# Will this change to a Trainium2 kernel pass its check?

The kernel runs 3 model parts in a row (nemotron, olmoe, olmo) on the 8 cores of one Trainium2 chip. It is written with Tile and Bass and kept as a source tree under src/, which a build step joins into one file. The check builds it, runs it in the instruction-level simulator with the race detector on, and compares the outputs with a reference. The source before the change passes.

## The change

~~~diff
--- a/src/common/arena.py
+++ b/src/common/arena.py
@@ -1,10 +1,12 @@
 from src.common.base import SIZE
+from src.common.stages import ORDER
 KB = 1024
 BANK = 2 * KB
 CONST = (0, 15 * KB)
 SCRATCH = (15 * KB, 8 * KB)
 ACTS = (23 * KB, 36 * KB)
 WEIGHTS = (59 * KB, 148 * KB)
+LENT = (23 * KB + 19200, 32768 - 19200, "OLMO_QKV")
 def width(shape, dtype):
     n = SIZE[dtype]
     for d in shape[1:]:
@@ -14,7 +16,8 @@
     def __init__(self, tc, sbuf, psum):
         self.tc, self.sbuf, self.psum = tc, sbuf, psum
         self.next_const, self.next_scratch = CONST[0], SCRATCH[0]
-        self.held = [(WEIGHTS[0], WEIGHTS[0] + WEIGHTS[1], -1)]
+        lent, size, stage = LENT
+        self.held = [(lent, lent + size, ORDER[stage]), (WEIGHTS[0], sum(WEIGHTS), -1)]
     def const(self, name, shape, dtype):
         at = self.next_const
         self.next_const += width(shape, dtype)
@@ -31,11 +34,11 @@
     def weight(self, name, shape, dtype, last, done):
         size, best = width(shape, dtype), None
         for i, (start, _, _) in enumerate(self.held):
-            j, free = i, -1
-            while j < len(self.held) and self.held[j][0] < start + size:
-                free = max(free, self.held[j][2])
+            j, end, free = i, start, -1
+            while j < len(self.held) and self.held[j][0] == end < start + size:
+                end, free = self.held[j][1], max(free, self.held[j][2])
                 j += 1
-            if self.held[j - 1][1] >= start + size and (best is None or free < best[0]):
+            if end >= start + size and (best is None or free < best[0]):
                 best = (free, start, i, j)
         free, start, i, j = best
         if free > done:
--- a/src/common/stages.py
+++ b/src/common/stages.py
@@ -3,6 +3,6 @@
 for _e in range(3):
     _NAMES += [f"MOE_GATE{_e + 1}", f"MOE_DOWN{_e}", f"MOE_UP{_e + 1}"]
 _NAMES += ["MOE_DOWN3"]
-_NAMES += ["OLMO_QKV", "OLMO_KEYS", "OLMO_VALUES", "OLMO_O", "OLMO_UP", "OLMO_DOWN"]
+_NAMES += ["OLMO_QKV", *(f"OLMO_{what}{i}" for what in ("KEYS", "VALUES") for i in range(4)), "OLMO_O", "OLMO_UP", "OLMO_DOWN"]
 ORDER = {name: i for i, name in enumerate(_NAMES)}
 
--- a/src/olmo/cache.py
+++ b/src/olmo/cache.py
@@ -7,7 +7,7 @@
 def loads(k, name, last):
     src = k.ins["olmo_" + name].rearrange("b h (s i) e -> (h s) b (i e)", i=BLOCKS)
     for i in range(PIECES):
-        k.stream.add(f"o_{name}{i}", src[:, i * N : (i + 1) * N, :], last)
+        k.stream.add(f"o_{name}{i}", src[:, i * N : (i + 1) * N, :], f"{last}{i}")
 def turn_keys(k, piece):
     nc, t, steps, banks = k.nc, k.stream[f"o_k_past{piece}"], [], [k.arena.bank(f"o_kt{piece}_{n}", [P, 2, BLOCKS * P], BF16, n) for n in range(4)]
     for n, i in enumerate(range(0, N, 2)):
--- a/src/olmo/layer.py
+++ b/src/olmo/layer.py
@@ -4,7 +4,7 @@
 from src.common.matmul import warm
 from src.olmo import attend, cache, final, mlp, oproj, plan, qkv
 from src.olmo.config import B, CHUNKS, HEADS, OWN, ROWS
-BESIDE_ATTENTION = "o_w_up1"
+BESIDE_ATTENTION = "o_w_up0"
 class State:
     pass
 def loads(k):
@@ -38,13 +38,14 @@
     attend.clear(k, s)
     for i in range(cache.PIECES):
         attend.scores(k, s, i)
-    k.stream.fill("OLMO_KEYS", BESIDE_ATTENTION)
+        k.stream.fill(f"OLMO_KEYS{i}", BESIDE_ATTENTION)
     attend.head_norms(k, s)
     attend.turn_scores(k, s)
     attend.softmax(k, s)
     attend.turn_probs(k, s)
     for i in range(cache.PIECES):
         attend.mix(k, s, i)
+        k.stream.fill(f"OLMO_VALUES{i}", BESIDE_ATTENTION)
     attend.send(k, s)
     warm(k, 60, 7)
     oproj.project(k, s)
--- a/src/olmo/plan.py
+++ b/src/olmo/plan.py
@@ -2,6 +2,6 @@
 PROBS, PROBS_BF, PROBS_T, NEW, MIX, PAY, RSTD = 5120, 7168, 8192, 3072, 3456, 3648, 3840
 X2, X2_BF, SILU, HID, SEND = 9216, 12288, 13824, 14592, 15360
 SQUARE2, GAINED, OWN = 16896, 17088, 17472
-MIX_ALL, Y_ALL, RECV, LAST = 23424, 24960, 26624, 28160
-ROWS, OUT = 29696, 19328
+MIX_ALL, Y_ALL, RECV, LAST = 34304, 17664, 5120, 6656
+ROWS, OUT = 13824, 9216
 
~~~

## Review

The change lends bytes from 23 KB + 19200 of the activation region to streamed weights, splits the OLMO_KEYS and OLMO_VALUES stages into four each, and moves tiles in src/olmo/plan.py. Which files make up src/?

~~~text
$ wc -l src/*
    1 src/NAME
  206 src/build.py
   48 src/common/arena.py
   10 src/common/base.py
   50 src/common/consts.py
   33 src/common/exchange.py
   25 src/common/kernel.py
   17 src/common/matmul.py
   24 src/common/norms.py
   33 src/common/pipeline.py
   34 src/common/rope.py
    5 src/common/softmax.py
    7 src/common/stages.py
   31 src/common/stream.py
    8 src/main.py
   57 src/nemotron/attend.py
   13 src/nemotron/config.py
   28 src/nemotron/down.py
   65 src/nemotron/layer.py
   46 src/nemotron/ln.py
   65 src/nemotron/oproj.py
   15 src/nemotron/output.py
   16 src/nemotron/plan.py
   42 src/nemotron/qkv.py
   48 src/nemotron/up.py
   68 src/olmo/attend.py
   22 src/olmo/cache.py
   14 src/olmo/config.py
   35 src/olmo/final.py
   66 src/olmo/layer.py
   35 src/olmo/mlp.py
   38 src/olmo/oproj.py
    6 src/olmo/plan.py
   44 src/olmo/qkv.py
   35 src/olmoe/attend.py
   39 src/olmoe/combine.py
   14 src/olmoe/config.py
   37 src/olmoe/experts.py
   95 src/olmoe/layer.py
   50 src/olmoe/oproj.py
   12 src/olmoe/plan.py
   60 src/olmoe/qkv.py
   40 src/schedule.py
 1637 total
~~~

The change moves calls to k.stream.fill in src/olmo/layer.py. In what order does the olmo layer run its stages, and where does each fill stand?

~~~text
$ cat -n src/olmo/layer.py | sed -n '1,80p'
1	from src.common.base import BF16, F32, P
2	from src.common.consts import Vectors, rotation, rows
3	from src.common.kernel import EXP_LN, SILU
4	from src.common.matmul import warm
5	from src.olmo import attend, cache, final, mlp, oproj, plan, qkv
6	from src.olmo.config import B, CHUNKS, HEADS, OWN, ROWS
7	BESIDE_ATTENTION = "o_w_up1"
8	class State:
9	    pass
10	def loads(k):
11	    qkv.loads(k)
12	    cache.loads(k, "k_past", "OLMO_KEYS")
13	    cache.loads(k, "v_past", "OLMO_VALUES")
14	    oproj.loads(k)
15	    mlp.loads(k)
16	def start(k):
17	    s = State()
18	    s.vec = Vectors(k, "o", [(n, rows(k.ins["olmo_" + n])) for n in ("g_qn", "g_kn", "g_a2", "g_m2")])
19	    s.angle_rows = qkv.angles(k)
20	    s.every = k.arena.const("o_every", [8, 2 * B], F32)
21	    s.turn = rotation(k, "o_turn", P // 2)
22	    return s
23	def prepare(k, s):
24	    s.vec.make(6)
25	    qkv.angle_columns(k, s)
26	def run(k, s, x, before, finish_before, store_rows):
27	    act, const = k.arena.act, k.arena.const
28	    s.x = x[:].rearrange("p r (j b) -> p j r b", j=OWN)
29	    s.every2 = const("o_every2", [8, B], F32)
30	    s.mix_all, s.y_all = act("o_mixg", [P, 8, HEADS * B], BF16, plan.MIX_ALL), act("o_yall", [P, 8, OWN * B], BF16, plan.Y_ALL)
31	    qkv.project(k, s)
32	    k.exchange.end()
33	    k.exchange.begin([before.out_all, s.mix_all, s.y_all, s.every2], 4)
34	    k.stream.fill("OLMO_QKV", BESIDE_ATTENTION)
35	    finish_before()
36	    before.send(k)
37	    attend.own_scores(k, s)
38	    attend.clear(k, s)
39	    for i in range(cache.PIECES):
40	        attend.scores(k, s, i)
41	    k.stream.fill("OLMO_KEYS", BESIDE_ATTENTION)
42	    attend.head_norms(k, s)
43	    attend.turn_scores(k, s)
44	    attend.softmax(k, s)
45	    attend.turn_probs(k, s)
46	    for i in range(cache.PIECES):
47	        attend.mix(k, s, i)
48	    attend.send(k, s)
49	    warm(k, 60, 7)
50	    oproj.project(k, s)
51	    warm(k, 60, 7)
52	    k.stream.hold(s.arrived)
53	    k.stream.fill("OLMO_O")
54	    store_rows()
55	    oproj.residual(k, s)
56	    k.exchange.end()
57	    s.recv, s.last = act("o_recv", [P, 8, CHUNKS * ROWS], BF16, plan.RECV), act("o_last", [P, 8, CHUNKS * ROWS], BF16, plan.LAST)
58	    k.exchange.begin([s.recv, s.last], 2)
59	    k.tables(SILU)
60	    mlp.hidden(k, s)
61	    k.tables(EXP_LN)
62	    mlp.down(k, s)
63	    warm(k, 20, 1)
64	    final.finish(k, s)
65	    k.exchange.end()
66	    final.output(k, s)
~~~

The earlier layers also use the activation region. Which plan numbers does src/olmoe/plan.py give?

~~~text
$ grep -rnE '[A-Z0-9_]+ = |^B|^P' src/olmoe/plan.py
1:SQUARE, GAINED = (3072, 0), (16224, 26624)
2:QK, TURN_TEMP, QR, V = 12288, 13312, 14336, 15360
3:KEY_ROW, SCORES = 15872, (16384, 16896)
4:PROBS, PROBS_BF, PROBS_T, MIX = (17408, 17920), (18432, 18688), (18944, 2048), (2304, 2560)
5:SEND_O, RECV_O, X2_ALL = (26624, 28672), (30720, 32768), (5120, 7168)
6:X2, PAY, X_OWN = 34816, (35840, 36096), 36352
7:RSTD, GATES = 9216, 9728
8:GATE, SILU, UPPED, HID = (12288, 14336), (16384, 17408), (26624, 28672), (30720, 31744)
9:SEND, RECV = (19328, 20864), (0, 1536)
10:Y = (34304, 34496)
11:Y_ALL = 32768
12:OWN_ROWS, OUT = 4096, 4608
~~~

The new plan puts MIX_ALL at 34304, which src/olmoe/plan.py line 10 also gives to Y, and Y_ALL at 17664, inside PROBS. Hazards so far: bytes shared with olmoe tiles that live on, remote writes into moved receive tiles, stream bytes over live activations. The olmoe combine stage likely leaves its last tiles to the start of olmo. Which tiles does it read and write, and at what offsets?

~~~text
$ cat -n src/olmoe/combine.py | sed -n '1,39p'
1	from src.common.base import ALU, BF16, F32, P
2	from src.common.exchange import GATHER, SCATTER
3	from src.common.matmul import accumulate
4	from src.olmoe import plan
5	from src.olmoe.config import OWN, T
6	NEXT = 48
7	PARTS = ((0, NEXT), (NEXT, T))
8	def collect(k, s, part, bank):
9	    (t0, t1), nc = PARTS[part], k.nc
10	    j, r = bank // 2, bank % 2 * 4
11	    dst = s.send[part][:, r : r + 4, j * (t1 - t0) : (j + 1) * (t1 - t0)]
12	    (nc.scalar.copy if bank % 2 else nc.vector.tensor_copy)(out=dst, in_=s.sums[bank][:, :, t0:t1])
13	def buffers(k, s):
14	    w, act = [OWN * (t1 - t0) for t0, t1 in PARTS], k.arena.act
15	    s.send = [act(f"e_send{n}", [P, 8, w[n]], BF16, plan.SEND[n]) for n in range(2)]
16	    s.recv = [act(f"e_recv{n}", [P, 8, w[n]], BF16, plan.RECV[n]) for n in range(2)]
17	    s.y_all = act("e_yall", [P, 8, w[0]], BF16, plan.Y_ALL)
18	def scatter(k, s, part):
19	    k.exchange.send(s.recv[part][:], s.send[part][:], SCATTER)
20	def fold(k, s, part):
21	    t0, t1 = PARTS[part]
22	    ps, y = k.arena.bank(f"e_fold{part}", [P, OWN, t1 - t0], F32, 4 + part), k.arena.act(f"e_yo{part}", [P, OWN, t1 - t0], BF16, plan.Y[part])
23	    accumulate(k.nc, ps[:].rearrange("p m t -> p (m t)"), [(k.consts.ident[:], s.recv[part][:, r, :]) for r in range(8)])
24	    k.nc.vector.tensor_tensor(out=y[:], in0=ps[:], in1=s.x2[:, :, t0:t1], op=ALU.add)
25	    s.y.append(y)
26	    if part == 0:
27	        s.arrived = k.exchange.send(s.y_all[:], y[:].rearrange("p m t -> p (m t)"), GATHER)
28	def rows(k, s):
29	    nc, act = k.nc, k.arena.act
30	    own, ps = act("e_own16", [P, OWN, T], BF16, plan.OWN_ROWS), k.arena.bank("e_out", [T, OWN, P], BF16, 7)
31	    for y, (t0, t1) in zip(s.y, PARTS):
32	        nc.scalar.copy(out=own[:, :, t0:t1], in_=y[:])
33	    for m in range(OWN):
34	        nc.tensor.transpose(ps[:, m, :], own[:, m, :], k.consts.ident[:])
35	    s.out = act("e_rows", [T, OWN * P], BF16, plan.OUT)
36	    nc.scalar.copy(out=s.out[:], in_=ps[:].rearrange("p m f -> p (m f)"))
37	def send(k, s):
38	    rows = s.out_all[:, :].rearrange("t (j r f) -> r t j f", r=8, j=OWN)
39	    k.exchange.to_first(s.out_all[:, :], lambda r: [(rows[r], s.out[:])])
~~~

Receive tiles are written by other cores. What orders such a write with the earlier uses of the same bytes?

~~~text
$ cat -n src/common/exchange.py | sed -n '1,33p'
1	from concourse.mybir import EngineType
2	from concourse.replica_groups import get_cc_xor_peer_info
3	from src.common.base import CORES
4	GROUP = [list(range(CORES))]
5	GATHER = "R p c -> S p R c"
6	GATHER_SUMS = "R p c -> S (R p) c"
7	SCATTER = "R p S c -> S p R c"
8	class Exchange:
9	    def __init__(self, k):
10	        self.k, self.tc, self.guard, self.round, self.free = k, k.tc, None, None, []
11	    def begin(self, tiles, sends):
12	        self.guard = self.tc.collective(replica_groups=GROUP, shared_outs=[t[tuple(slice(None) for _ in t.shape)] for t in tiles], sems=sends)
13	        self.round = self.guard.__enter__()
14	        self.free = list(self.round.sems)
15	    def end(self):
16	        self.guard.__exit__(None, None, None)
17	    def send(self, into, source, pattern):
18	        sem = self.free.pop(0)
19	        how = {"rearrange": pattern} if pattern == SCATTER else {"repeat": pattern}
20	        return self.round.wait_inc(sem, self.round.remote_dma_broadcast_einops(into, source, remote_sem=sem, **how), acquire=[into])
21	    def to_first(self, whole, parts):
22	        sem = self.free.pop(0)
23	        for arm in self.tc.SwitchCoreId([EngineType.Pool]):
24	            rank = arm.logical % CORES
25	            peers = [get_cc_xor_peer_info(arm.logical - rank + r, r, node_id_4=int(arm) // 128) for r in range(CORES)]
26	            for into, source in parts(rank):
27	                if rank:
28	                    to = peers[rank]
29	                    self.round.remote_dma(into, source, remote_sem=sem, pid=to.peer_pid, routing_id=to.peer_routing_id, dma_engine_mask=to.peer_dma_mask)
30	                else:
31	                    self.k.nc.gpsimd.dma_start(out=into, in_=source)
32	            if not rank:
33	                self.round.wait_inc(sem, len(parts(0)) * sum(p.peer_dma_mask.bit_count() for p in peers[1:]), acquire=[whole])
~~~

src/olmo/layer.py line 30 allocates mix_all at 34304 before line 35 runs finish_before, and src/olmoe/combine.py line 32 reads y, placed at plan.Y = (34304, 34496). Does olmoe.finish call combine.rows?

~~~text
$ cat -n src/olmoe/layer.py | sed -n '80,95p'
80	    for b in range(4):
81	        experts.down(k, s, EXPERTS - 1, b)
82	        combine.collect(k, s, 0, b)
83	    combine.scatter(k, s, 0)
84	    k.stream.fill(f"MOE_DOWN{EXPERTS - 1}")
85	    for b in range(4):
86	        combine.collect(k, s, 1, b)
87	    combine.scatter(k, s, 1)
88	    turn_keys(0)
89	    turn_keys(1)
90	    combine.fold(k, s, 0)
91	    turn_keys(2)
92	    turn_keys(3)
93	def finish(k, s):
94	    combine.fold(k, s, 1)
95	    combine.rows(k, s)
~~~

How the library treats a new tile at an explicit offset over a still used one decides this hazard. Where does the library handle overlapping offsets and releases?

~~~text
$ grep -rnE 'overlap|released|use.after' docs
(library or docs, not printed)
~~~

src/olmoe/layer.py lines 93 to 95 run fold part 1 and rows inside finish; they read x2 (plan 34816) and y (34304), which the new mix_all, 8 * 2 * 48 * 2 = 1536 bytes from 34304, covers. The docs grep pointed to 02-tile.md line 48. What does it say of overlapping offsets?

~~~text
$ cat -n docs/trainium-docs/programming-models/02-tile.md | sed -n '44,72p'
(library or docs, not printed)
~~~

The second unknown is what the collective does to its shared_outs when it begins. Where does lib/concourse define and use it?

~~~text
$ grep -rnE shared_outs lib/concourse
(library or docs, not printed)
~~~

02-tile.md line 48 says a tile's first write waits for the last use of earlier written tiles on its bytes. y1 (34496) would be written after the collective opens with mix_all over it. The lib grep pointed to tile.py lines 2329 to 2528. Does opening the collective touch shared_outs as a write?

~~~text
$ cat -n lib/concourse/tile.py | sed -n '2425,2500p'
(library or docs, not printed)
~~~

The place of x2 is still taken from the plan. Where does src/olmoe/oproj.py put s.x2 and with what shape?

~~~text
$ cat -n src/olmoe/oproj.py | sed -n '10,50p'
10	def residual(k, s):
11	    s.x_own = k.arena.act("e_xown", [P, OWN, T], BF16, plan.X_OWN)
12	    k.nc.vector.tensor_copy(out=s.x_own[:], in_=s.x[:, :, k.ds(k.pid_vector, 1), :].rearrange("p j r t -> p j (r t)"))
13	def project(k, s):
14	    w = k.stream["e_wo"]
15	    for j in range(OWN):
16	        send, steps = k.arena.act(f"e_sendo{j}", [P, 8, T], BF16, plan.SEND_O[j]), []
17	        for b in range(2):
18	            ps, engine = k.arena.bank(f"e_o{j}{b}", [P, 4, T], F32, 4 + 2 * j + b), k.nc.scalar if b else k.nc.vector
19	            column = lambda i: slice((j * 8 + b * 4 + i) * P, (j * 8 + b * 4 + i + 1) * P)
20	            matmuls = [how for i in range(4) for how in sum_of(ps[:, i, :], [(w[:, h, column(i)], s.mix[h][:]) for h in range(HEADS)], i == 0)]
21	            steps.append((ps, matmuls, engine, lambda b=b, ps=ps, put=copy(engine), send=send: put(out=send[:, b * 4 : b * 4 + 4, :], in_=ps[:])))
22	        k.pipeline.run(steps, [w, *s.mix, send])
23	        s.arrived = k.exchange.send(s.recv_o[j][:], send[:], SCATTER)
24	def fold(k, s):
25	    nc, act, bank, const = k.nc, k.arena.act, k.arena.bank, k.arena.scratch
26	    s.x2, square = act("e_x2", [P, OWN, T], F32, plan.X2), const("e_x2q", [P, OWN, T], BF16)
27	    for j in range(OWN):
28	        ps, pay, g = bank(f"e_x2ps{j}", [P, T], F32, j), act(f"e_pay{j}", [P, T], BF16, plan.PAY[j]), s.vec["g_m"][:, j : j + 1]
29	        accumulate(nc, ps[:], [(k.consts.ident[:], s.recv_o[j][:, r, :]) for r in range(8)] + [(k.consts.ident[:], s.x_own[:, j, :])])
30	        nc.vector.tensor_scalar(out=pay[:], in0=ps[:], scalar1=g, scalar2=None, op0=ALU.mult)
31	        s.arrived = k.exchange.send(s.x2_all[j][:], pay[:], GATHER)
32	        nc.scalar.activation(out=square[:, j, :], in_=ps[:], func=ACT.Square)
33	        nc.vector.tensor_copy(out=s.x2[:, j, :], in_=ps[:])
34	    sums, own = bank("e_sums2", [1, T], F32, 2), const("e_own2", [1, T], F32)
35	    row_sums(k, sums[:], [square[:, j, :] for j in range(OWN)])
36	    nc.vector.tensor_copy(out=own[:], in_=sums[:])
37	    k.exchange.send(s.every2[:], own[:], GATHER_SUMS)
38	def second_norm(k, s):
39	    nc, act, bank, const = k.nc, k.arena.act, k.arena.bank, k.arena.scratch
40	    total, gates = const("e_total2", [T, 1], F32), const("e_gates32", [T, EXPERTS], F32)
41	    over_cores(k, total, s.every2, bank("e_totps", [T, 1], F32, 5))
42	    rsqrt(k, total[:], total[:], 1.0 / D, EPS)
43	    nc.vector.tensor_scalar(out=gates[:], in0=s.gates[:], scalar1=total[:], scalar2=None, op0=ALU.mult)
44	    row, rows = bank("e_row2", [P, T], F32, 6), bank("e_rows2", [P, EXPERTS, T], F32, 7)
45	    spread(k, row[:], total[:], T)
46	    for e in range(EXPERTS):
47	        spread(k, rows[:, e, :], gates[:, e : e + 1], T)
48	    s.rstd_row, s.gate_rows = act("e_rstdrow", [P, T], F32, plan.RSTD), act("e_gaterows", [P, EXPERTS, T], F32, plan.GATES)
49	    nc.vector.tensor_copy(out=s.rstd_row[:], in_=row[:])
50	    nc.scalar.copy(out=s.gate_rows[:], in_=rows[:])
~~~

tile.py line 2487 gives shared_aps as release= to the first barrier signal, unless the group is an HBM sibling pair; src/olmoe/oproj.py line 26 puts x2 (2 * 128 * 4 = 1024 bytes) at 34816. Open question: does a released range count as a write of the tile? What do lines 76 to 100 of 02-tile.md say about a released tile and its claim on the bytes?

~~~text
$ cat -n docs/trainium-docs/programming-models/02-tile.md | sed -n '74,100p'
(library or docs, not printed)
~~~

The lines read do not say outright that release at a signal claims the tile, though 02-tile.md line 87 counts other cores' writes as users of a tile and has the signal that allows them list the tile, in its release= (or synchronizes= of remote_sem_update) or in the collective's shared_outs. That claim is likely. Question for the check: does the build find the cycle between the opening of the collective, x2 and y1?

## Verdict

1. The change moves MIX_ALL to 34304, lends 19200 to 32768 to the stream and splits the cache stages.
2. mix_all is 8 * 2 * 48 * 2 = 1536 bytes, 34304 to 35840 (src/olmo/layer.py line 30). It covers y0 (34304), y1 (34496) and x2 (34816, 1024 bytes; src/olmoe/plan.py lines 6 and 10). Before, it lay at 23424, clear of these.
3. src/olmo/layer.py line 33 opens the collective with mix_all in shared_outs; tile.py line 2487 passes it as release to the signal. Line 35 then runs finish_before.
4. There src/olmoe/combine.py line 24 reads x2 and writes y1, and line 32 reads y0. By 02-tile.md line 48 a first write waits for the last use of earlier written tiles on its bytes. If the release claims mix_all (likely), the signal waits for the x2 read of line 24, while that same instruction's write of y1 waits for mix_all's last use, which comes after the signal. This cycle weighs most: deadlock.
5. Y_ALL, 17664 + 1536 = 19200, ends where the lent range starts, and the old olmoe PROBS there is earlier.
6. RECV 5120 and LAST 6656 to 8192 cover PROBS and PROBS_BF, up to PROBS_T at 8192; the signal of src/olmo/layer.py line 58 should follow their uses by the same release rule.
7. Still open: olmoe tiles in the lent bytes; weighed as less likely to fire.

Forecast: deadlock.

## The check

~~~text
tile_stack_nemotron_olmoe_olmo.py: 41 modules, 1477 lines
E   concourse.bass_interp.DeadlockException: Deadlock detected!
E   Tile o_w_gate1_5685 (needed by I-7644, InstRemoteWaitInc from src/common/stream.py:21) is waiting for a slot of tag 'offset=175104 bytes=16384 bufs=1 align_bytes=32' of pool 'plan' (bufs=1); live tiles on the bytes of that tag's free slots: o_k_past0_4081.
E   Tile o_mixg_4903 (needed by I-5026, InstRemoteDMABroadcastHostgenTriggerAnt from src/common/exchange.py:13) is waiting for a slot of tag 'offset=57856 bytes=1536 bufs=1 align_bytes=32' of pool 'plan' (bufs=1); live tiles on the bytes of that tag's free slots: e_x2_2399.
E   If tiles on the same bytes must be live at the same time, give one of them other bytes, for example with offset= or a larger ring window.
Core 0 deadlocked waiting for tile slot o_w_gate1_5685 (space=SB, bytes=2097152, tag=Some("offset=175104 bytes=16384 bufs=1 align_bytes=32_plan_95")) in I-7644
Core 0 deadlocked waiting for tile slot o_mixg_4903 (space=SB, bytes=196608, tag=Some("offset=57856 bytes=1536 bufs=1 align_bytes=32_plan_95")) in I-5026
(cores stuck: [0]; every core's waits and its program are in check.log)
1 failed
~~~

## Finding the cause

The build stopped in Tile's scheduler: o_mixg at 57856 - 23552 = 34304 waits for the live e_x2, and o_w_gate1 for o_k_past0. Which lines of src/olmo/oproj.py last read mix_all, and which tiles are written only after?

~~~text
$ cat -n src/olmo/oproj.py | sed -n '1,38p'
1	from src.common.base import ACT, ALU, BF16, F32, P
2	from src.common.exchange import GATHER, GATHER_SUMS
3	from src.common.matmul import accumulate, spread
4	from src.common.norms import over_cores, row_sums, rsqrt
5	from src.olmo import plan
6	from src.olmo.config import B, CHUNKS, D, EPS, HEADS, OWN
7	def loads(k):
8	    k.stream.add("o_wo", k.ins["olmo_w_o"].rearrange("(c p) n -> p c n", p=P), "OLMO_O")
9	def project(k, s):
10	    nc, act, bank, const = k.nc, k.arena.act, k.arena.bank, k.arena.scratch
11	    ps = bank("o_o", [P, OWN, B], F32, 0)
12	    for m in range(OWN):
13	        accumulate(nc, ps[:, m, :], [(k.stream["o_wo"][:, c, m * P : (m + 1) * P], s.mix_all[:, c // HEADS, c % HEADS * B : (c % HEADS + 1) * B]) for c in range(CHUNKS)])
14	    pay, square = act("o_pay", [P, OWN, B], BF16, plan.PAY), const("o_y2", [P, OWN, B], BF16)
15	    nc.scalar.activation(out=square[:], in_=ps[:], func=ACT.Square)
16	    for m in range(OWN):
17	        nc.vector.tensor_scalar(out=pay[:, m, :], in0=ps[:, m, :], scalar1=s.vec["g_a2"][:, m : m + 1], scalar2=None, op0=ALU.mult)
18	    k.exchange.send(s.y_all[:], pay[:].rearrange("p m b -> p (m b)"), GATHER)
19	    sums, own = bank("o_sums2", [1, B], F32, 1), const("o_own2", [1, B], F32)
20	    row_sums(k, sums[:], [square[:, m, :] for m in range(OWN)])
21	    nc.vector.tensor_copy(out=own[:], in_=sums[:])
22	    s.arrived = k.exchange.send(s.every2[:], own[:], GATHER_SUMS)
23	def residual(k, s):
24	    nc, act, const = k.nc, k.arena.act, k.arena.scratch
25	    total, ps = const("o_total2", [B, 1], F32), k.arena.bank("o_rstd", [P, B], F32, 2)
26	    over_cores(k, total, s.every2, k.arena.bank("o_totps", [B, 1], F32, 3))
27	    rsqrt(k, total[:], total[:], 1.0 / D, EPS)
28	    spread(k, ps[:], total[:], B)
29	    rstd = act("o_rstdrow", [P, B], F32, plan.RSTD)
30	    nc.vector.tensor_copy(out=rstd[:], in_=ps[:])
31	    s.x2, s.x2_bf = act("o_x2", [P, CHUNKS, B], F32, plan.X2), act("o_x2b", [P, CHUNKS, B], BF16, plan.X2_BF)
32	    y, wide = s.y_all[:].rearrange("p r (m b) -> p (r m) b", m=OWN), rstd[:, None, :].to_broadcast([P, 8, B])
33	    halves = [(slice(j * 8, j * 8 + 8), s.x[:, j, :, :]) for j in range(2)]
34	    for rows, x in halves:
35	        nc.vector.tensor_tensor(out=s.x2[:, rows, :], in0=y[:, rows, :], in1=wide, op=ALU.mult)
36	        nc.vector.tensor_tensor(out=s.x2_bf[:, rows, :], in0=s.x2[:, rows, :], in1=x, op=ALU.add)
37	    for rows, x in halves:
38	        nc.vector.tensor_tensor(out=s.x2[:, rows, :], in0=s.x2[:, rows, :], in1=x, op=ALU.add)
~~~

One message names o_w_gate1 on the bytes of o_k_past0. In which order does src/olmo/mlp.py queue its weights, and where does it write its own activations?

~~~text
$ cat -n src/olmo/mlp.py | sed -n '1,35p'
1	from src.common.base import ACT, ALU, BF16, F32, P
2	from src.common.exchange import SCATTER
3	from src.common.pipeline import sum_of
4	from src.olmo import plan
5	from src.olmo.config import B, CHUNKS, ROWS, UP
6	HALVES = 2
7	def loads(k):
8	    for n in ("w_gate", "w_up", "w_down"):
9	        src = k.ins["olmo_" + n].rearrange("(c p) n -> p c n", p=P)
10	        step = src.shape[1] // HALVES
11	        for i in range(HALVES):
12	            k.stream.add(f"o_{n}{i}", src[:, i * step : (i + 1) * step, :], "OLMO_DOWN" if n == "w_down" else "OLMO_UP")
13	def _hidden(k, s, name, bank):
14	    ps = k.arena.bank(f"o_{name}_ps", [P, UP, B], F32, bank)
15	    for i in range(HALVES):
16	        w = k.stream[f"o_{name}{i}"]
17	        pairs = lambda m: [(w[:, c, m * P : (m + 1) * P], s.x2_bf[:, i * 8 + c, :]) for c in range(8)]
18	        k.pipeline.stream([how for m in range(UP) for how in sum_of(ps[:, m, :], pairs(m), i == 0 and m == 0, i == HALVES - 1)], [ps, w, s.x2_bf])
19	    return ps
20	def hidden(k, s):
21	    si, s.hid = k.arena.act("o_si", [P, UP, B], BF16, plan.SILU), k.arena.act("o_hid", [P, UP, B], BF16, plan.HID)
22	    k.nc.scalar.activation(out=si[:], in_=_hidden(k, s, "w_gate", 3)[:], func=ACT.Silu)
23	    k.nc.vector.tensor_tensor(out=s.hid[:], in0=si[:], in1=_hidden(k, s, "w_up", 4)[:], op=ALU.mult)
24	def down(k, s):
25	    nc, send = k.nc, k.arena.act("o_send", [P, 8, CHUNKS, ROWS], BF16, plan.SEND)
26	    banks, step = [k.arena.bank(f"o_d{q}", [P, 4, B], F32, (5, 6, 7, 0)[q]) for q in range(4)], UP // HALVES
27	    for i in range(HALVES):
28	        w = k.stream[f"o_w_down{i}"]
29	        pairs = lambda m: [(w[:, c, m * P : (m + 1) * P], s.hid[:, i * step + c, :]) for c in range(step)]
30	        for q, ps in enumerate(banks):
31	            k.pipeline.stream([how for m in range(4) for how in sum_of(ps[:, m, :], pairs(q * 4 + m), i == 0 and m == 0, i == HALVES - 1)], [ps, w, s.hid])
32	    for q, ps in enumerate(banks):
33	        dst, src = send[:, :, q * 4 : q * 4 + 4, :].rearrange("p s m t -> p m s t"), ps[:].rearrange("p m (s t) -> p m s t", t=ROWS)
34	        (nc.scalar.copy if q % 2 else nc.vector.tensor_copy)(out=dst, in_=src)
35	    k.exchange.send(s.recv[:], send[:].rearrange("p s m t -> p s (m t)"), SCATTER)
~~~

The last layer parts place o_rows and o_out at their new offsets. Which tiles does src/olmo/final.py still read when it writes them?

~~~text
$ cat -n src/olmo/final.py | sed -n '1,35p'
1	from src.common.base import ACT, ALU, AXIS, BF16, F32, P
2	from src.common.exchange import GATHER
3	from src.common.matmul import accumulate
4	from src.common.norms import rsqrt
5	from src.olmo import plan
6	from src.olmo.config import B, CHUNKS, D, EPS, ROWS
7	def finish(k, s):
8	    nc, act, bank, const = k.nc, k.arena.act, k.arena.bank, k.arena.scratch
9	    wide = [P, CHUNKS, ROWS]
10	    ps = bank("o_y", wide, F32, 2)
11	    flat = ps[:].rearrange("p m t -> p (m t)")
12	    accumulate(nc, flat, [(k.consts.ident[:], s.recv[:, r, :]) for r in range(8)])
13	    square = act("o_y2f", [P, CHUNKS * ROWS], BF16, plan.SQUARE2)
14	    nc.scalar.activation(out=square[:], in_=flat, func=ACT.Square)
15	    gained = act("o_yg", wide, F32, plan.GAINED)
16	    nc.vector.tensor_tensor(out=gained[:], in0=ps[:], in1=s.vec["g_m2"][:, :, None].to_broadcast(wide), op=ALU.mult)
17	    sums = bank("o_sums3", [P, CHUNKS * ROWS], F32, 1)
18	    accumulate(nc, sums[:], [(k.consts.ones[:], square[:])])
19	    rstd = const("o_rstd3", [P, ROWS], F32)
20	    nc.vector.tensor_reduce(out=rstd[:], in_=sums[:].rearrange("p (m t) -> p t m", t=ROWS), axis=AXIS.X, op=ALU.add)
21	    rsqrt(k, rstd[:], rstd[:], 1.0 / D, EPS)
22	    nc.vector.tensor_tensor(out=gained[:], in0=gained[:], in1=rstd[:, None, :].to_broadcast(wide), op=ALU.mult)
23	    s.y = act("o_yo", wide, BF16, plan.OWN)
24	    nc.vector.tensor_tensor(out=s.y[:], in0=gained[:], in1=s.x2[:, :, k.ds(k.pid_vector * ROWS, ROWS)], op=ALU.add)
25	    k.exchange.send(s.last[:], s.y[:].rearrange("p m t -> p (m t)"), GATHER)
26	def output(k, s):
27	    nc, act = k.nc, k.arena.act
28	    rows, out = act("o_rows", [P, CHUNKS, B], BF16, plan.ROWS), act("o_out", [B, CHUNKS, P], BF16, plan.OUT)
29	    nc.vector.tensor_copy(out=rows[:].rearrange("p m (r t) -> p m r t", t=ROWS), in_=s.last[:].rearrange("p r (m t) -> p m r t", t=ROWS))
30	    for half in range(2):
31	        ps = k.arena.bank(f"o_outp{half}", [B, 8, P], BF16, 3 + half)
32	        for i in range(8):
33	            nc.tensor.transpose(ps[:, i, :], rows[:, half * 8 + i, :], k.consts.ident[:])
34	        (nc.scalar.copy if half else nc.vector.tensor_copy)(out=out[:, half * 8 : half * 8 + 8, :], in_=ps[:])
35	    nc.sync.dma_start(out=k.outs[2][:, :], in_=out[:].rearrange("b m f -> b (m f)"))
~~~

The wait of o_w_gate1 may be a second cycle or a result of the first. Which instructions does check.log show stuck around these two tiles?

~~~text
$ grep -rnE 'waiting for|live tiles|k_past0|o_mixg|e_x2_|e_yo1' check.log
2:Core 0, ins I-5027, InstRegisterAlu from src/common/exchange.py:13 deadlocked waiting for instruction I-5026, InstRemoteDMABroadcastHostgenTriggerAnt from src/common/exchange.py:13 to start in instruction I-5027
3:Core 0, ins I-5043, InstTensorTensor from src/olmoe/combine.py:24 deadlocked waiting for instruction I-5026, InstRemoteDMABroadcastHostgenTriggerAnt from src/common/exchange.py:13 to start in instruction I-5043
4:Core 0, ins I-5047, InstTensorCopy from src/olmoe/combine.py:32 deadlocked waiting for instruction I-5043, InstTensorTensor from src/olmoe/combine.py:24 to complete in instruction I-5047
5:Core 0, ins I-5048, InstMatmult from src/olmoe/combine.py:34 deadlocked waiting for instruction I-5047, InstTensorCopy from src/olmoe/combine.py:32 to complete in instruction I-5048
6:Core 0, ins I-5049, InstMatmult from src/olmoe/combine.py:34 deadlocked waiting for instruction I-5047, InstTensorCopy from src/olmoe/combine.py:32 to complete in instruction I-5049
7:Core 0, ins I-5049, InstMatmult from src/olmoe/combine.py:34 deadlocked waiting for instruction I-5048, InstMatmult from src/olmoe/combine.py:34 to start in instruction I-5049
8:Core 0, ins I-5051, InstTensorCopy from src/olmoe/combine.py:36 deadlocked waiting for instruction I-5049, InstMatmult from src/olmoe/combine.py:34 to complete in instruction I-5051
9:Core 0, ins I-5051, InstTensorCopy from src/olmoe/combine.py:36 deadlocked waiting for instruction I-5048, InstMatmult from src/olmoe/combine.py:34 to complete in instruction I-5051
10:Core 0, ins I-5051, InstTensorCopy from src/olmoe/combine.py:36 deadlocked waiting for instruction I-5047, InstTensorCopy from src/olmoe/combine.py:32 to start in instruction I-5051
11:Core 0, ins I-5052, BassTileSwitchBlock from src/common/exchange.py:23 deadlocked waiting for instruction I-5026, InstRemoteDMABroadcastHostgenTriggerAnt from src/common/exchange.py:13 to complete in instruction I-5052
12:Core 0, ins I-5052, BassTileSwitchBlock from src/common/exchange.py:23 deadlocked waiting for instruction I-5051, InstTensorCopy from src/olmoe/combine.py:36 to complete in instruction I-5052
13:Core 0, ins I-5052, BassTileSwitchBlock from src/common/exchange.py:23 deadlocked waiting for instruction I-5027, InstRegisterAlu from src/common/exchange.py:13 to start in instruction I-5052
14:Core 0, ins I-5631, InstTensorTensor from src/olmo/attend.py:10 deadlocked waiting for instruction I-5043, InstTensorTensor from src/olmoe/combine.py:24 to start in instruction I-5631
15:Core 0, ins I-5633, InstMemset from src/olmo/attend.py:49 deadlocked waiting for instruction I-5052, BassTileSwitchBlock from src/common/exchange.py:23 to start in instruction I-5633
16:Core 0, ins I-7637, InstRemoteWaitInc from src/common/pipeline.py:25 deadlocked waiting for instruction I-5049, InstMatmult from src/olmoe/combine.py:34 to start in instruction I-7637
[cut]
~~~

src/olmo/oproj.py line 13 is the read of mix_all in project; x2, x2_bf and o_send are written later. check.log lines 2 to 16 lead from I-5026 and I-5043 to a wait of src/common/pipeline.py. The question is whether MIX_ALL at 15360 removes the stop and lets the check pass.

The message names o_mixg (57856 - 23552 = 34304) waiting for e_x2. src/common/exchange.py line 13 releases mix_all in the opening signal I-5026, called at src/olmo/layer.py line 33. That signal must wait for the last read of x2, I-5043 at src/olmoe/combine.py line 24, which finish_before runs at line 35. check.log line 3 shows I-5043 waiting for I-5026 to start, so the two wait on each other. The change set this off by moving MIX_ALL from 23424 to 34304, over y0, y1 and x2. The stuck o_w_gate1 on o_k_past0 is likely a result, since check.log line 16 shows an instruction of pipeline.py waiting for a combine transpose. The bytes 15360 to 16896 belong in olmo to SEND, which src/olmo/mlp.py writes after mix_all is read.

~~~diff
--- a/src/olmo/plan.py
+++ b/src/olmo/plan.py
@@ -2,6 +2,6 @@
 PROBS, PROBS_BF, PROBS_T, NEW, MIX, PAY, RSTD = 5120, 7168, 8192, 3072, 3456, 3648, 3840
 X2, X2_BF, SILU, HID, SEND = 9216, 12288, 13824, 14592, 15360
 SQUARE2, GAINED, OWN = 16896, 17088, 17472
-MIX_ALL, Y_ALL, RECV, LAST = 34304, 17664, 5120, 6656
+MIX_ALL, Y_ALL, RECV, LAST = 15360, 17664, 5120, 6656
 ROWS, OUT = 13824, 9216
 
~~~

The build should order the kernel and all 8 cores should run to the end, with outputs matching the reference. The lent bytes from 19200 to 32768 stay clear of olmo activations. The remaining risk is a hazard in the lent bytes or in the stream that the deadlock hid.

~~~text
tile_stack_nemotron_olmoe_olmo.py: 41 modules, 1477 lines
Relative error of output 0 in the simulator: 5.372e-03
Relative error of output 1 in the simulator: 6.168e-03
Relative error of output 2 in the simulator: 7.955e-03
1 passed
~~~

## Why

The change moved MIX_ALL in src/olmo/plan.py to 34304, so o_mixg covered 34304 to 35840, where olmoe keeps y0, y1 and x2. src/olmo/layer.py line 33 opens the exchange with mix_all; line 35 then runs finish_before, whose fold reads x2 and writes y1 (src/olmoe/combine.py line 24). Tile's scheduler stopped the build: o_mixg, needed by signal I-5026, waited for e_x2, while the fold instruction I-5043 waited for I-5026 to start. The messages do not say whether y1's bytes caused this second wait. Changing MIX_ALL alone to 15360 passed, and the o_w_gate1 wait disappeared too.

In these runs, opening the exchange before finish_before failed with mix_all over x2, y0 and y1, and held with it clear of them, at 23424 before the change and 15360 after the fix.

Read before the verdict: src/olmo/layer.py:1-80, src/olmoe/combine.py:1-39, src/common/exchange.py:1-33, src/olmoe/layer.py:80-95, docs/trainium-docs/programming-models/02-tile.md:44-72, lib/concourse/tile.py:2425-2500, src/olmoe/oproj.py:10-50, docs/trainium-docs/programming-models/02-tile.md:74-100.
